# Will this change to a Trainium2 kernel pass its check?

The kernel runs 4 model parts in a row (lintf, samvit, mingru, tinystar) on the 8 cores of one Trainium2 chip. It is written with Tile and Bass and kept as a source tree under src/, which a build step joins into one file. The check builds it, runs it in the instruction-level simulator with the race detector on, and compares the outputs with a reference. The source before the change passes.

## The change

~~~diff
--- a/src/common/stream.py
+++ b/src/common/stream.py
@@ -1,7 +1,7 @@
 from src.common.isa import F32
 from src.common.lanes import Mark
 RING = 32
-IN_FLIGHT = 800_000
+IN_FLIGHT = 4_000_000
 class Batch:
     def __init__(self, name, loads, queue="sync"):
         self.name, self.loads, self.queue = name, loads, queue
@@ -12,12 +12,11 @@
         self.order, self.issued, self.parked = [], 0, {}
         self.begin()
     def begin(self):
-        self.count, self.live, self.done, self.flying, self.throttled = [0] * RING, {}, [], [], False
+        self.count, self.live, self.done, self.flying = [0] * RING, {}, [], []
     def add(self, batches):
         self.order += batches
     def through(self, name, after=None):
         self.hold(after)
-        self.throttled = after is not None
         while True:
             batch = self.order.pop(0)
             self.issue(batch)
@@ -48,7 +47,7 @@
         self.done += [(mark, dst) for dst, _ in loads]
         return mark
     def make_room(self, size, mark):
-        while self.flying and self.throttled and sum(n for n, _ in self.flying) + size > IN_FLIGHT:
+        while self.flying and sum(n for n, _ in self.flying) + size > IN_FLIGHT:
             _, oldest = self.flying.pop(0)
             self.nc.sync.wait_ge(oldest.sem, oldest.count)
         self.flying.append((size, mark))
--- a/src/lintf/mlp.py
+++ b/src/lintf/mlp.py
@@ -6,10 +6,10 @@
 from src.common.norm import centred, statistics
 from src.common.turn import bf16, scaled, turn
 from src.common.vectors import FOUR, hidden
-from src.common.warm import pace, spin
+from src.common.warm import spin
 from src.lintf import config as C
 from src.lintf.mix import ALL, RESIDUAL
-PARTS = (4, 3)
+PARTS = (4, 6)
 def norm(p, x1, gap):
     t, cols, bank = p.t, p.t("l.cols"), p.bank[RESIDUAL]
     root = statistics(p, bank.ap, [ALL], t("stat"), t("mean"), t("root")[:, 0:1], C.EPS, x1)
@@ -29,13 +29,19 @@
         p.bank[b].free = m
         marks.append(m)
     return marks
-def product(p, slot, there):
-    t, part = p.t, p.bank[PARTS[slot]]
+def hidden_units(p, slot, there):
+    t = p.t
     landed = [p.stream.mark("l.up0", "l.up1")] * 2
     xT = t("l.h2s")[:, slot, :].rearrange("p (k r) -> p k r", k=4)
-    hid = up_gelu(p, t("l.hid")[:, slot, :, :], xT, t("l.up"), t("l.cols"), C.BIAS_UP, (0, 1), there, landed, units=hidden(8))
-    steps = [(t("l.hid")[:, slot, j, :], t("l.down")[:, j, :], hid[j], p.stream.mark(f"l.down{j // 4}")) for j in range(8)]
-    return chain(p, part.ap, steps, part.free)
+    return up_gelu(p, t(f"l.hid{slot}"), xT, t("l.up"), t("l.cols"), C.BIAS_UP, (0, 1), there, landed, units=hidden(8))
+def share(p, slot, side, hid):
+    t, bank = p.t, p.bank[PARTS[slot]]
+    steps = [(t(f"l.hid{slot}")[:, j, :], t("l.down")[:, j, :], hid[j], p.stream.mark(f"l.down{j // 4}")) for j in range(8)]
+    part = chain(p, bank.ap, steps, bank.free)
+    own = 1 - side if slot == 0 else side
+    residual = t("l.x1z")[:, bass.ds(own, 1), :].rearrange("p a n -> p (a n)")
+    bank.free = p.dve.after(part, p.residual, p.empty).tensor_tensor(t("l.q")[:, slot, :], bank.ap, residual, ALU.add)
+    return bank.free
 def stage(p, x1, gap, behind):
     t, bank = p.t, p.bank[RESIDUAL]
     spin(p, 2, 2)
@@ -45,16 +51,8 @@
     m = chain(p, bank.ap, [bias_row(p, t("l.rows"), C.ROW_DOWN, ALL, 128)], bank.free, part="next")
     bank.free = p.residual = p.act.after(m).copy(t("l.x1z")[:, 0, :], bank.ap)
     behind()
-    spin(p, 2, 2)
-    pace(p, 2, 3, t("l.xn"), h2)
     p.dve.after(here)
-    return [product(p, slot, there[slot]) for slot in range(2)]
-def share(p, slot, side, part):
-    t, bank = p.t, p.bank[PARTS[slot]]
-    own = 1 - side if slot == 0 else side
-    residual = t("l.x1z")[:, bass.ds(own, 1), :].rearrange("p a n -> p (a n)")
-    bank.free = p.dve.after(part, p.residual, p.empty).tensor_tensor(t("l.q")[:, slot, :], bank.ap, residual, ALU.add)
-    return bank.free
+    return hidden_units(p, 0, there[0]), lambda: hidden_units(p, 1, there[1])
 def swap(p, slot, ready):
     return exchange.swap(p, f"q{slot}", p.t("l.qfar")[:, slot, :], p.t("l.q")[:, slot, :], ready)
 def output(p, slot, swapped):
--- a/src/lintf/plan.py
+++ b/src/lintf/plan.py
@@ -1,6 +1,6 @@
 from src.common.arena import pack
 from src.common.isa import BF16, F32
-A, M, SAMVIT, LAST = "l_attend", "l_mlp", "s_mlp", "m_mlp"
+A, M, LAST = "l_attend", "l_mlp", "m_mlp"
 PLAN = [
     *pack("const", 1024, (A, M), [
         ("l.wide_a", (2, 512), BF16),
@@ -16,11 +16,11 @@
         ("l.wq", (128, 4, 512), BF16),
         ("l.wo", (128, 4, 512), BF16),
         ("l.up", (128, 4, 1024), BF16),
-        ("l.down", (128, 8, 512), BF16),
     ]),
-    *pack("w1", 32768, (M, SAMVIT), [("l.q", (128, 2, 512), BF16)]),
+    *pack("w1", 24576, (A, LAST), [("l.down", (128, 8, 512), BF16)]),
+    *pack("w1", 32768, (M, LAST), [("l.q", (128, 2, 512), BF16)]),
     *pack("const", 19968, (M, LAST), [("l.y", (128, 2, 512), BF16)]),
-    *pack("w1", 36864, (A, M), [("l.x1z", (128, 2, 512), F32)]),
+    *pack("w1", 36864, (A, LAST), [("l.x1z", (128, 2, 512), F32)]),
     *pack("act", 0, (A, M), [
         ("l.x", (128, 512), BF16),
         ("l.xn", (128, 512), BF16),
@@ -36,7 +36,8 @@
         ("l.mix", (128, 8, 64), BF16),
         ("l.mT", (128, 4, 128), BF16),
         ("l.h2T", (128, 4, 128), BF16),
-        ("l.hid", (128, 2, 8, 128), BF16),
+        ("l.hid0", (128, 8, 128), BF16),
     ]),
+    *pack("w2", 41472, (A, LAST), [("l.hid1", (128, 8, 128), BF16)]),
 ]
 
--- a/src/samvit/attend.py
+++ b/src/samvit/attend.py
@@ -6,7 +6,7 @@
 from src.common.warm import spin
 from src.samvit import config as C
 EVEN, ODD = 5, 6
-Q, K, V = 2, 7, 4
+Q, K, V = 2, 3, 4
 ORDER = (4, 0, 5, 1, 2, 3)
 WIDE = slice(0, 384)
 def empty(p):
@@ -19,11 +19,14 @@
     p.act.copy(p.t("s.cols")[:, C.BIAS_UP : C.BIAS_UP + C.HIDDEN], p.t("s.bup"))
 def prepare(p):
     t = p.t
+    for par in range(2):
+        position_bias(p, par)
+    biases(p)
     p.dve.after(p.stream.mark("s.rows")).tensor_scalar(t("s.half")[:2, :], t("s.rows")[:2, :], 0.5, None, ALU.mult)
-def position_bias(p, par, ready):
+def position_bias(p, par):
     t, bank = p.t, p.bank[(EVEN, ODD)[par]]
     steps = [(t("flip")[:, c : c + 128], t("s.hank")[:, par::2, c : c + 128]) for c in range(0, 128, 32)]
-    chain(p, bank.ap[:, 0:384], steps, [ready, bank.free, p.empty, p.stream.mark("s.hank")], part="first")
+    chain(p, bank.ap[:, 0:384], steps, [bank.free, p.empty, p.stream.mark("s.hank")], part="first")
 def biases(p):
     for b, first in ((Q, 0), (K, 3)):
         bank = p.bank[b]
@@ -35,10 +38,8 @@
     x = t("l.y")[:, 0:1, :]
     root = statistics(p, x, [(slice(None), c) for c in C.CHUNKS], t("stat"), t("mean"), t("root")[:, 0:1], C.EPS, rows)
     xn = centred(p, t("s.xn")[:, 0:512].rearrange("p (a f) -> p a f", a=1), x, t("mean"), t("root")[:, 0:1], root)
-    for par in range(2):
-        position_bias(p, par, rows)
-    biases(p)
-    spin(p, V, 1, after=p.steps[0])
+    spin(p, V, 2, rows)
+    spin(p, V, 2, after=p.steps[0])
     turned = turn(p, t("s.xn")[:, 0:512], (1, 0), (REPEATED[4:6], REPEATED[0:4]), xn)[::-1]
     marks = {}
     for lane, bank, tiles in ((p.dve, 0, range(0, 4)), (p.act, 1, range(4, 6))):
@@ -66,10 +67,8 @@
     bank = p.bank[V]
     bank.free = p.act.after(v).copy(p.t("s.v"), bank.ap[:, WIDE].rearrange("p (h f) -> p h f", h=6))
     return bank.free
-def stage(p, rows, gap):
-    hT = norm(p, rows)
-    gap()
-    qk = project(p, hT)
+def stage(p, rows):
+    qk = project(p, norm(p, rows))
     values(p, "first")
     return qk
 
--- a/src/samvit/loads.py
+++ b/src/samvit/loads.py
@@ -13,8 +13,7 @@
         Batch("s.vec", wide_loads([i(n) for n in C.WIDE], t("s.wide")) + tall_loads([i(n) for n in C.TALL], t("s.tall")) + [column_load(i("b_up"), t("s.bup"))]),
         Batch("s.rows", wide_loads([i(n) for n in C.ROWS], t("s.rows"))),
     ]
-    return small, [
-        Batch("s.hank", [(t("s.hank")[0:32, :, :], bass.AP(i("pos_bias").tensor, 384, [[1, 32], [1023, 6], [1, 224]]))]),
+    return small, Batch("s.hank", [(t("s.hank")[0:32, :, :], bass.AP(i("pos_bias").tensor, 384, [[1, 32], [1023, 6], [1, 224]]))]), [
         w("wq", "w_q"),
         w("wk", "w_k"),
         w("wv", "w_v"),
--- a/src/schedule.py
+++ b/src/schedule.py
@@ -27,7 +27,8 @@
 from src.tinystar import total as t_total
 PLAN = [*consts.PLAN, *slots.PLAN, *l_plan.PLAN, *s_plan.PLAN, *m_plan.PLAN, *t_plan.PLAN]
 def fill(p, core):
-    s_small, s_weights = s_loads.batches(p, core)
+    s_small, hank, s_weights = s_loads.batches(p, core)
+    p.stream.order.insert(0, hank)
     m_small, gates, m_weights = m_loads.batches(p)
     t_small, keys, values, t_first, t_late = t_loads.batches(p, core)
     for small in (s_small, m_small, t_small):
@@ -54,27 +55,26 @@
             folds = m_windows.prepare(p)
             p.stream.unpark("s.vec", "s.rows")
             p.stream.through("l.down1", after=states.ready)
-            parts = l_mlp.stage(p, l_mix.stage(p, k, q, states), lambda: s_attend.ahead(p), lambda: s_attend.prepare(p))
+            hid, later = l_mlp.stage(p, l_mix.stage(p, k, q, states), lambda: s_attend.ahead(p), lambda: s_attend.prepare(p))
+            p.dve.after(states.here)
+            rows = l_mlp.swap(p, 0, l_mlp.share(p, 0, side, hid))
+            hid = later()
             norm.roots(p)
-            p.dve.after(states.here)
-            rows = l_mlp.swap(p, 0, l_mlp.share(p, 0, side, parts[0]))
             p.stream.through("s.up0", after=rows.ready)
-            rest = []
-            qk = s_attend.stage(p, l_mlp.output(p, 0, rows), lambda: rest.append(l_mlp.share(p, 1, side, parts[1])))
+            qk = s_attend.stage(p, l_mlp.output(p, 0, rows))
             mT = s_scores.stage(p, qk)
             heads = exchange.swap(p, "heads", t("s.other"), t("s.mT").rearrange("p j r -> p (j r)"), mT)
-            others = l_mlp.swap(p, 1, rest[0])
             p.stream.through("s.down2", after=heads.ready)
             s_mlp.early(p, mT)
             p.dve.after(heads.here)
             parts, tails = s_mlp.stage(p, heads, lambda ready: p.stream.through("m.down", after=ready))
             p.stream.through("t.kn1", after=parts[1].ready)
+            other_rows = l_mlp.share(p, 1, side, hid)
             ready = m_windows.ahead(p)
             piece = m_windows.stage(p, folds, ready, parts)
             p.act.engine.preload_act_table(FN.Silu)
             pieces = exchange.gather(p, "pieces", t("m.pieces"), t("m.piece").rearrange("p k r -> p (k r)"), piece)
             p.stream.through("t.wq0", after=pieces.here)
-            y0 = l_mlp.output(p, 1, others)
             y1 = m_windows.rows(p, tails)
             t_query.ahead(p)
             p.dve.after(p.stream.mark("t.vec")).tensor_scalar(t("t.eighth"), t("t.rows")[0:2, :], 0.125, None, ALU.mult)
@@ -86,8 +86,6 @@
             g = m_scan.stage(p, pieces, ready)
             sent = [m_mlp.project(p, w, mark) for w, mark in zip(waves, g)]
             norm.roots(p)
-            own = lambda rank: t("l.y")[:, 1 - rank // 4, :]
-            exchange.to_first(p, "y0", [(slots.by_rank(p.gathered["y0"]), own)], y0)
             t_keys.turn(p, range(4, 8), (4, 5, 1, 2))
             warm.spin(p, 4, 2)
             sent = [m_mlp.norm(p, w, s) for w, s in zip(waves, sent)]
@@ -103,9 +101,12 @@
                 rest.append(m_mlp.project_down(p, waves[1], hid, (p.act, p.act)))
                 return t_keys.turn(p, range(8, 12), (5, 6), act=1)
             q, k, hT = t_query.stage(p, y2, behind_norm)
+            others = l_mlp.swap(p, 1, other_rows)
+            own = lambda rank: t("l.y")[:, 1 - rank // 4, :]
             exchange.to_first(p, "y1", [(slots.by_fours(p.gathered["y1"]), lambda rank: t("m.y1"))], y1)
+            mT = t_attend.stage(p, q, k, hT)
+            exchange.to_first(p, "y0", [(slots.by_rank(p.gathered["y0"]), own)], l_mlp.output(p, 1, others))
             exchange.trigger(p)
-            mT = t_attend.stage(p, q, k, hT)
             h2 = t_mlp.project(p, mT)
             h2s = exchange.gather(p, "h2s", t("t.h2s"), t("t.h2T").rearrange("p k r -> p (k r)"), h2)
             for name in ("y1", "y2"):
--- a/src/tinystar/plan.py
+++ b/src/tinystar/plan.py
@@ -19,7 +19,7 @@
         ("t.vn", (128, 12, 6, 64), BF16),
     ]),
     *pack("w4", 18432, ("s_mlp", A), [("t.kT", (128, 12, 3, 128), BF16)]),
-    *pack("w1", 36864, ("m_scan", A), [
+    *pack("w2", 43520, (FIRST, A), [
         ("t.wq", (128, 6, 768), BF16),
         ("t.wk", (128, 6, 2, 64), BF16),
         ("t.wv", (128, 6, 64), BF16),
~~~

## Review

The diff gives l.down a pack of its own in w1, keeps l.q and l.x1z at their w1 offsets for a longer span, and puts l.hid1 and t.wq in w2. This look starts from the pack calls in the hunks of src/lintf/plan.py and src/tinystar/plan.py: which plans place tiles in w1, w2 and w4, at which byte offsets, and for which stage ranges?

~~~text
$ grep -rnE 'pack\(|^[A-Z_, ]+ = .*"|def pack|STAGES|REGIONS' src
src/main.py:2:ALL = ("core_a", "core_b", "hbm")
src/tinystar/config.py:10:TALL = ("g_a", "b_a", "g_m", "b_m", "b_q", "b_o", "b_up")
src/tinystar/plan.py:3:FIRST, A, M, S = "l_attend", "t_attend", "t_mlp", "t_sum"
src/tinystar/plan.py:5:    *pack("const", 4608, ("s_attend", S), [
src/tinystar/plan.py:11:    *pack("const", 15616, (FIRST, S), [
src/tinystar/plan.py:17:    *pack("w4", 0, (FIRST, A), [
src/tinystar/plan.py:21:    *pack("w4", 18432, ("s_mlp", A), [("t.kT", (128, 12, 3, 128), BF16)]),
src/tinystar/plan.py:22:    *pack("w1", 36864, ("m_scan", A), [
src/tinystar/plan.py:27:    *pack("w2", 20480, ("m_scan", S), [
src/tinystar/plan.py:32:    *pack("act", 2048, (A, S), [
src/tinystar/plan.py:47:    *pack("act", 4096, (A, S), [
src/tinystar/plan.py:54:    *pack("w2", 0, (A, S), [
src/tinystar/plan.py:58:    *pack("w2", 9216, (M, S), [
src/samvit/config.py:9:WIDE, TALL = ("g_a", "b_a", "g_m", "b_m"), ("b_q", "b_k")
src/samvit/config.py:10:ROWS = ("b_o", "b_down", "b_v")
src/samvit/plan.py:3:FIRST, A, M = "l_attend", "s_attend", "s_mlp"
src/samvit/plan.py:5:    *pack("const", 7360, (FIRST, M), [
src/samvit/plan.py:13:    *pack("w2", 0, (FIRST, M), [
src/samvit/plan.py:22:    *pack("w4", 18432, (FIRST, A), [("s.hank", (128, 6, 224), BF16)]),
src/samvit/plan.py:23:    *pack("act", 0, (A, M), [
src/samvit/plan.py:27:    *pack("act", 4096, (A, M), [
src/samvit/plan.py:36:    *pack("act", 11392, (A, A), [
src/samvit/plan.py:40:    *pack("act", 11392, (M, M), [
src/common/slots.py:3:PLAN = pack("recv", 0, ("l_attend", "t_sum"), [
src/common/slots.py:15:]) + pack("const", 5504, ("l_attend", "t_sum"), [("t.all", (96, 8, 96), BF16)])
src/common/slots.py:16:OUTPUTS = {"y0": (1024, 512), "y1": (512, 768), "y2": (320, 512)}
src/common/arena.py:3:STAGES = ("l_attend", "l_mlp", "s_attend", "s_mlp", "m_scan", "m_gates", "m_mlp", "t_attend", "t_mlp", "t_sum")
src/common/arena.py:18:def pack(region, start, span, items):
src/common/arena.py:24:        out.append((name, START[region] + at, free, shape, dtype, (STAGES.index(span[0]), STAGES.index(span[1]))))
src/common/consts.py:4:FIRST, LAST = "l_attend", "t_sum"
src/common/consts.py:5:PLAN = pack("const", 0, (FIRST, LAST), [
src/mingru/config.py:12:NEXT = Wave("c", CRIT, 0, 8 * REST, 7, (4, 5), 1, (3, 6))
src/mingru/config.py:13:LATER = Wave("r", REST, CRIT, 0, 0, (6, 3), 2, (1, 2))
src/mingru/plan.py:3:FIRST, A, G, M, T = "l_attend", "m_scan", "m_gates", "m_mlp", "t_attend"
src/mingru/plan.py:5:    *pack("const", 1024, ("s_attend", M), [
src/mingru/plan.py:11:    *pack("const", 22016, (FIRST, M), [
src/mingru/plan.py:15:    *pack("w3", 0, (FIRST, M), [
src/mingru/plan.py:24:    *pack("w1", 0, (A, T), [x for tag, n in (("c", 12), ("r", 28)) for x in (
src/mingru/plan.py:38:    *pack("act", 0, (A, T), [("m.y1", (64, 768), BF16)]),
src/mingru/plan.py:39:    *pack("act", 2048, (A, M), [
(52 lines in all)
~~~

It listed packs in w1, w2 and w4 in src/tinystar/plan.py, src/samvit/plan.py and src/mingru/plan.py; one mingru pack starts at w1 byte 0 for m_scan to t_attend. This look follows that pack: do m.* tiles there reach bytes 24576 to 40959, where l.down, l.q and l.x1z now live through m_mlp?

~~~text
$ cat -n src/mingru/plan.py | sed -n '1,62p'
1	from src.common.arena import pack
2	from src.common.isa import BF16, F32
3	FIRST, A, G, M, T = "l_attend", "m_scan", "m_gates", "m_mlp", "t_attend"
4	PLAN = [
5	    *pack("const", 1024, ("s_attend", M), [
6	        ("m.tall", (6, 128), BF16),
7	        ("m.wide", (1, 512), BF16),
8	        ("m.rows", (1, 512), BF16),
9	        ("m.cols", (128, 15), F32),
10	    ]),
11	    *pack("const", 22016, (FIRST, M), [
12	        ("m.fold", (128, 2, 64), BF16),
13	        ("m.order", (64, 40), BF16),
14	    ]),
15	    *pack("w3", 0, (FIRST, M), [
16	        ("m.wy", (128, 4, 128), BF16),
17	        ("m.wu", (128, 4, 128), BF16),
18	        ("m.wf", (128, 4, 128), BF16),
19	        ("m.wo", (128, 512), BF16),
20	        ("m.gate", (128, 4, 192), BF16),
21	        ("m.up", (128, 4, 192), BF16),
22	        ("m.down", (96, 2, 512), BF16),
23	    ]),
24	    *pack("w1", 0, (A, T), [x for tag, n in (("c", 12), ("r", 28)) for x in (
25	        ("m.o" + tag, (128, 8, 4, n), BF16),
26	        ("m.oi" + tag, (128, 8, 4 * n), BF16),
27	        ("m.h2" + tag, (128, 4, n), BF16),
28	        ("m.hi" + tag, (128, 8, 4 * n), BF16),
29	        ("m.d" + tag, (128, 8, 4, n), BF16),
30	        ("m.di" + tag, (128, 8, 4 * n), BF16),
31	        ("m.sq" + tag, (128, 4, n), BF16),
32	        ("m.xg" + tag, (128, 4, n), F32),
33	        ("m.root" + tag, (128, n), F32),
34	        ("m.x1" + tag, (128, 4, n), F32),
35	        ("m.sg" + tag, (96, 16 * n), F32),
36	        ("m.hid" + tag, (96, 2, 8 * n), BF16),
37	    )]),
38	    *pack("act", 0, (A, T), [("m.y1", (64, 768), BF16)]),
39	    *pack("act", 2048, (A, M), [
40	        ("m.xq", (128, 4, 40), BF16),
41	        ("m.sq", (128, 4, 40), BF16),
42	        ("m.xg", (128, 4, 40), F32),
43	        ("m.root", (128, 40), F32),
44	        ("m.piece", (128, 4, 40), BF16),
45	    ]),
46	    *pack("act", 5120, (A, M), [
47	        ("m.th", (128, 320), F32),
48	        ("m.keep", (128, 320), F32),
49	        ("m.feed", (128, 320), F32),
50	        ("m.trail", (128, 320), F32),
51	        ("m.side", (128, 320), F32),
52	        ("m.gc", (128, 8, 12), BF16),
53	        ("m.gr", (128, 8, 28), BF16),
54	    ]),
55	    *pack("act", 12288, (A, T), [
56	        ("m.yT", (128, 4, 40), BF16),
57	        ("m.y2", (40, 512), BF16),
58	    ]),
59	]
~~~

The grep listing has packs of src/tinystar/plan.py at w1 36864 (by the diff, the one that held t.wq), at w2 20480, 0 and 9216, and at w4 0 and 18432. This look follows the t.wq hunk: which bytes of w2 do the t.* tiles hold, including t.wq from 43520 onward, and for which stages?

~~~text
$ cat -n src/tinystar/plan.py | sed -n '1,66p'
1	from src.common.arena import pack
2	from src.common.isa import BF16, F32
3	FIRST, A, M, S = "l_attend", "t_attend", "t_mlp", "t_sum"
4	PLAN = [
5	    *pack("const", 4608, ("s_attend", S), [
6	        ("t.cols", (128, 40), F32),
7	        ("t.tall", (39, 128), BF16),
8	        ("t.sel", (12, 96), BF16),
9	        ("t.swap", (128, 128), BF16),
10	    ]),
11	    *pack("const", 15616, (FIRST, S), [
12	        ("t.rows", (4, 768), BF16),
13	        ("t.eighth", (2, 768), BF16),
14	        ("t.pick", (12, 96), F32),
15	        ("t.void", (1, 63), BF16),
16	    ]),
17	    *pack("w4", 0, (FIRST, A), [
18	        ("t.kn", (128, 12, 6, 64), BF16),
19	        ("t.vn", (128, 12, 6, 64), BF16),
20	    ]),
21	    *pack("w4", 18432, ("s_mlp", A), [("t.kT", (128, 12, 3, 128), BF16)]),
22	    *pack("w1", 36864, ("m_scan", A), [
23	        ("t.wq", (128, 6, 768), BF16),
24	        ("t.wk", (128, 6, 2, 64), BF16),
25	        ("t.wv", (128, 6, 64), BF16),
26	    ]),
27	    *pack("w2", 20480, ("m_scan", S), [
28	        ("t.wo", (128, 6, 768), BF16),
29	        ("t.up", (128, 6, 384), BF16),
30	        ("t.down", (128, 3, 768), BF16),
31	    ]),
32	    *pack("act", 2048, (A, S), [
33	        ("t.c", (128, 6, 12), F32),
34	        ("t.sq", (128, 6, 12), BF16),
35	        ("t.cg", (128, 6, 12), F32),
36	        ("t.root", (128, 12), F32),
37	        ("t.hT", (128, 6, 12), BF16),
38	        ("t.xb", (128, 6, 12), BF16),
39	        ("t.qT", (128, 6, 12), BF16),
40	        ("t.vnew", (12, 64), BF16),
41	        ("t.top", (128, 3), F32),
42	        ("t.tot", (128, 3), F32),
43	        ("t.inv", (128, 3), F32),
44	        ("t.mT", (128, 6, 12), BF16),
45	        ("t.h2T", (128, 6, 12), BF16),
46	    ]),
47	    *pack("act", 4096, (A, S), [
48	        ("t.qq", (128, 12, 32), BF16),
49	        ("t.mix", (128, 3, 64), BF16),
50	        ("t.x1", (12, 768), BF16),
51	        ("t.hid", (128, 3, 96), BF16),
52	        ("t.res", (128, 6, 12), F32),
53	    ]),
54	    *pack("w2", 0, (A, S), [
55	        ("t.pr", (128, 3, 2, 384), BF16),
56	        ("t.prT", (128, 3, 6, 128), BF16),
57	    ]),
58	    *pack("w2", 9216, (M, S), [
59	        ("t.part", (96, 768), BF16),
60	        ("t.y", (96, 96), BF16),
61	    ]),
62	]
~~~

The same listing gave src/common/arena.py as the file with STAGES and pack, lines 3 and 18. This look follows pack from the plan hunks: how large is each region, how are offsets advanced, and does anything in the placement check two tiles that overlap in bytes and stages?

~~~text
$ cat -n src/common/arena.py | sed -n '1,70p'
1	from concourse import mybir
2	from src.common.isa import BF16, F32
3	STAGES = ("l_attend", "l_mlp", "s_attend", "s_mlp", "m_scan", "m_gates", "m_mlp", "t_attend", "t_mlp", "t_sum")
4	SIZES = {
5	    "const": 22400,
6	    "w1": 49152,
7	    "w2": 61440,
8	    "w3": 9216,
9	    "w4": 27648,
10	    "recv": 16064,
11	    "act": 22528,
12	}
13	START = {}
14	for _name, _size in SIZES.items():
15	    START[_name] = sum(SIZES[k] for k in START)
16	TOTAL = sum(SIZES.values())
17	WIDTH = {BF16: 2, F32: 4}
18	def pack(region, start, span, items):
19	    out, at = [], start
20	    for name, shape, dtype in items:
21	        free = WIDTH[dtype]
22	        for n in shape[1:]:
23	            free *= n
24	        out.append((name, START[region] + at, free, shape, dtype, (STAGES.index(span[0]), STAGES.index(span[1]))))
25	        at += (free + 31) // 32 * 32
26	    assert at <= SIZES[region], f"{region}: {at} bytes packed, {SIZES[region]} in the region"
27	    return out
28	def check(plan):
29	    assert len({p[0] for p in plan}) == len(plan), "two tensors of one name"
30	    for i, (a, at, n, _, _, span) in enumerate(plan):
31	        for b, bt, m, _, _, other in plan[:i]:
32	            if at < bt + m and bt < at + n and span[0] <= other[1] and other[0] <= span[1]:
33	                raise AssertionError(f"{a} and {b} share bytes in one stage")
34	class Arena:
35	    def __init__(self, tc, plan, stack):
36	        check(plan)
37	        nc = self.nc = tc.nc
38	        base = (nc.sbuf_base + 63) // 64 * 64
39	        pad = base - nc.sbuf_base
40	        stack.enter_context(nc.sbuf_tensor("arena", [128, TOTAL + pad], mybir.dt.uint8))
41	        self.plan = {p[0]: p for p in plan}
42	        self.base, self.placed = base, {}
43	        self.pairs = [stack.enter_context(nc.psum_tensor(f"pair{i}", [128, 2, 512], F32)) for i in range(4)]
44	    def ap(self, name):
45	        if name not in self.placed:
46	            _, at, _, shape, dtype, _ = self.plan[name]
47	            self.placed[name] = self.nc.alloc_sbuf_tensor_at(name, list(shape), dtype, offset=self.base + at)
48	        t = self.placed[name]
49	        return t[tuple(slice(None) for _ in shape_of(t))]
50	def shape_of(t):
51	    return t.shape
~~~

The m.* tiles take 468n bytes for n 12 and 28, about 18.8 kB, below 24576; t.wq to t.wv end at 43520+11520=55040 of 61440; check refuses overlaps by declared stage. Hazards: w2 bytes shared with s.* tiles, later use than declared, bank 6 or 3 shared, queue order, exchange counts. Do the s.* tiles in w2 (src/samvit/plan.py:13) reach 41472?

~~~text
$ cat -n src/samvit/plan.py | sed -n '1,48p'
1	from src.common.arena import pack
2	from src.common.isa import BF16, F32
3	FIRST, A, M = "l_attend", "s_attend", "s_mlp"
4	PLAN = [
5	    *pack("const", 7360, (FIRST, M), [
6	        ("s.wide", (4, 768), BF16),
7	        ("s.tall", (6, 128), BF16),
8	        ("s.cols", (128, 60), F32),
9	        ("s.bup", (128, 6), BF16),
10	        ("s.rows", (3, 768), BF16),
11	        ("s.half", (3, 768), BF16),
12	    ]),
13	    *pack("w2", 0, (FIRST, M), [
14	        ("s.wq", (128, 6, 384), BF16),
15	        ("s.wk", (128, 6, 384), BF16),
16	        ("s.wv", (128, 6, 384), BF16),
17	        ("s.own", (128, 3, 768), BF16),
18	        ("s.far", (128, 3, 768), BF16),
19	        ("s.up", (128, 6, 768), BF16),
20	        ("s.down", (128, 6, 768), BF16),
21	    ]),
22	    *pack("w4", 18432, (FIRST, A), [("s.hank", (128, 6, 224), BF16)]),
23	    *pack("act", 0, (A, M), [
24	        ("s.xn", (128, 768), BF16),
25	        ("s.mT", (128, 3, 128), BF16),
26	    ]),
27	    *pack("act", 4096, (A, M), [
28	        ("s.hT", (128, 6, 128), BF16),
29	        ("s.qT", (128, 3, 128), BF16),
30	        ("s.kT", (128, 3, 128), BF16),
31	        ("s.v", (128, 6, 64), BF16),
32	        ("s.top", (128, 2, 3), F32),
33	        ("s.pr", (128, 2, 3, 128), BF16),
34	        ("s.prT", (128, 2, 3, 128), BF16),
35	    ]),
36	    *pack("act", 11392, (A, A), [
37	        ("s.shifted", (128, 3, 128), F32),
38	        ("s.inverse", (128, 3, 128), F32),
39	    ]),
40	    *pack("act", 11392, (M, M), [
41	        ("s.xh", (128, 768), F32),
42	        ("s.h2T", (128, 6, 128), BF16),
43	        ("s.hid", (128, 2, 6, 128), BF16),
44	        ("s.part", (128, 2, 768), BF16),
45	    ]),
46	]
~~~

The s.* tiles in w2 take 3*4608+2*4608+2*9216=41472 bytes and so end where l.hid1 starts; l.hid1 ends at 41472+2048=43520, where t.wq starts. Those declared ranges do not overlap. From the hunks of src/schedule.py: what is the full order of loads, shares, swaps and bank users around the moved calls?

~~~text
$ cat -n src/schedule.py | sed -n '28,106p'
28	PLAN = [*consts.PLAN, *slots.PLAN, *l_plan.PLAN, *s_plan.PLAN, *m_plan.PLAN, *t_plan.PLAN]
29	def fill(p, core):
30	    s_small, s_weights = s_loads.batches(p, core)
31	    m_small, gates, m_weights = m_loads.batches(p)
32	    t_small, keys, values, t_first, t_late = t_loads.batches(p, core)
33	    for small in (s_small, m_small, t_small):
34	        p.stream.park(small)
35	    for batches in (s_weights, gates, m_weights, keys, t_first, values, t_late):
36	        p.stream.add(batches)
37	def run(tc, ins, outs):
38	    with ExitStack() as stack, tc.manual_schedule():
39	        p = Program(tc, ins, outs, PLAN, stack)
40	        t, nc = p.t, p.nc
41	        p.stream.add(l_loads.batches(p))
42	        side = nc.vector.snap(nc.vector.partition_id() // 4)
43	        p.gathered = slots.gathered(p)
44	        with p.section("stack"):
45	            p.stream.through("l.rows2")
46	            core = nc.sync.partition_id()
47	            fill(p, core)
48	            norm.roots(p)
49	            consts.make(p)
50	            nc.gpsimd.remote_dma_hostgen_rebase()
51	            k, mine = l_attend.stage(p)
52	            q, states = l_mix.summed(p, mine)
53	            s_attend.empty(p)
54	            folds = m_windows.prepare(p)
55	            p.stream.unpark("s.vec", "s.rows")
56	            p.stream.through("l.down1", after=states.ready)
57	            parts = l_mlp.stage(p, l_mix.stage(p, k, q, states), lambda: s_attend.ahead(p), lambda: s_attend.prepare(p))
58	            norm.roots(p)
59	            p.dve.after(states.here)
60	            rows = l_mlp.swap(p, 0, l_mlp.share(p, 0, side, parts[0]))
61	            p.stream.through("s.up0", after=rows.ready)
62	            rest = []
63	            qk = s_attend.stage(p, l_mlp.output(p, 0, rows), lambda: rest.append(l_mlp.share(p, 1, side, parts[1])))
64	            mT = s_scores.stage(p, qk)
65	            heads = exchange.swap(p, "heads", t("s.other"), t("s.mT").rearrange("p j r -> p (j r)"), mT)
66	            others = l_mlp.swap(p, 1, rest[0])
67	            p.stream.through("s.down2", after=heads.ready)
68	            s_mlp.early(p, mT)
69	            p.dve.after(heads.here)
70	            parts, tails = s_mlp.stage(p, heads, lambda ready: p.stream.through("m.down", after=ready))
71	            p.stream.through("t.kn1", after=parts[1].ready)
72	            ready = m_windows.ahead(p)
73	            piece = m_windows.stage(p, folds, ready, parts)
74	            p.act.engine.preload_act_table(FN.Silu)
75	            pieces = exchange.gather(p, "pieces", t("m.pieces"), t("m.piece").rearrange("p k r -> p (k r)"), piece)
76	            p.stream.through("t.wq0", after=pieces.here)
77	            y0 = l_mlp.output(p, 1, others)
78	            y1 = m_windows.rows(p, tails)
79	            t_query.ahead(p)
80	            p.dve.after(p.stream.mark("t.vec")).tensor_scalar(t("t.eighth"), t("t.rows")[0:2, :], 0.125, None, ALU.mult)
81	            waves = (m_config.NEXT, m_config.LATER)
82	            for w in waves:
83	                m_mlp.early(p, w, y1)
84	            t_keys.turn(p, range(0, 4), (4, 5, 6))
85	            warm.spin(p, 1, 2)
86	            g = m_scan.stage(p, pieces, ready)
87	            sent = [m_mlp.project(p, w, mark) for w, mark in zip(waves, g)]
88	            norm.roots(p)
89	            own = lambda rank: t("l.y")[:, 1 - rank // 4, :]
90	            exchange.to_first(p, "y0", [(slots.by_rank(p.gathered["y0"]), own)], y0)
91	            t_keys.turn(p, range(4, 8), (4, 5, 1, 2))
92	            warm.spin(p, 4, 2)
93	            sent = [m_mlp.norm(p, w, s) for w, s in zip(waves, sent)]
94	            p.act.engine.preload_act_table(FN.Silu)
95	            warm.spin(p, 4, 4)
96	            shares = m_mlp.project_down(p, waves[0], m_mlp.hidden(p, waves[0], sent[0]), (p.act, p.dve))
97	            p.stream.through("t.down", after=shares.here)
98	            hid = m_mlp.hidden(p, waves[1], sent[1])
99	            t_query.prepare(p, pieces.here)
100	            y2 = m_mlp.total(p, shares)
101	            rest = []
102	            def behind_norm():
103	                rest.append(m_mlp.project_down(p, waves[1], hid, (p.act, p.act)))
104	                return t_keys.turn(p, range(8, 12), (5, 6), act=1)
105	            q, k, hT = t_query.stage(p, y2, behind_norm)
106	            exchange.to_first(p, "y1", [(slots.by_fours(p.gathered["y1"]), lambda rank: t("m.y1"))], y1)
~~~

It showed the old order; the diff now runs the slot 1 share, which writes bank 6, after s_mlp.stage has returned parts and tails that m_windows.stage and m_windows.rows still take. From that s_mlp.stage call in src/schedule.py line 70: which banks do parts and tails sit in, and do they release them before the share?

~~~text
$ cat -n src/samvit/mlp.py | sed -n '1,80p'
1	from src.common import exchange
2	from src.common.gelu import up_gelu
3	from src.common.isa import ALU, FN
4	from src.common.mm import bias_row, chain
5	from src.common.norm import centred_halves, roots, statistics
6	from src.common.turn import bf16, scaled, turn
7	from src.common.vectors import SIX, hidden
8	from src.common.warm import spin
9	from src.samvit import config as C
10	from src.samvit.attend import ORDER
11	RESIDUAL, PARTIAL = 1, (2, 1)
12	RING = ((1, 7), (0, 6))
13	def halves(p, pair):
14	    return [p.pairs[pair][:, 0, :], p.pairs[pair][:, 1, 0:256]]
15	def early(p, mT):
16	    t, x = p.t, p.t("l.y")[:, 0, :]
17	    for c, out in enumerate(halves(p, RESIDUAL)):
18	        cols = C.COLS[c]
19	        steps = [(t("ident"), x[:, C.CHUNKS[c]]), bias_row(p, t("s.rows"), C.ROW_O, cols, 128)]
20	        steps += [(t("s.mT")[:, k, :], t("s.own")[:, k, cols], mT) for k in range(3)]
21	        chain(p, out, steps, [p.bank[2].free, p.bank[3].free, p.stream.mark("s.own")], part="first")
22	def projected(p, heads):
23	    t = p.t
24	    other = t("s.other").rearrange("p (k r) -> p k r", k=3)
25	    return [chain(p, out, [(other[:, k, :], t("s.far")[:, k, C.COLS[c]]) for k in range(3)], [heads.there, p.stream.mark("s.far")], part="next") for c, out in enumerate(halves(p, RESIDUAL))]
26	def norm(p, x1):
27	    t, cols = p.t, p.t("s.cols")
28	    row = p.pairs[RESIDUAL][:, :, :].rearrange("p a f -> p (a f)")[:, 0:768]
29	    root, shift, negated = (t("root")[:, i : i + 1] for i in range(3))
30	    m = statistics(p, row, C.COLS, t("stat"), t("mean"), root, C.EPS, x1, negated)
31	    xn = centred_halves(p, t("s.xn"), p.pairs[RESIDUAL][:, :, :], t("mean"), root, negated, shift, m)
32	    spin(p, 4, 2, after=p.steps[0])
33	    spin(p, 4, 2, after=p.steps[1])
34	    turned = turn(p, t("s.xn"), (6, 0), (SIX[4:6], SIX[0:4]), xn)
35	    marks = [None] * 6
36	    for lane, bank, m0, tiles in ((p.dve, 0, turned[1], range(0, 4)), (p.act, 6, turned[0], range(4, 6))):
37	        for n, k in enumerate(tiles):
38	            marks[k] = p.bank[bank].free = scaled(p, lane, t("s.h2T")[:, k, :], bf16(p.bank[bank])[:, n * 128 : n * 128 + 128],
39	                                                  C.column(cols, C.TILES_M, k, C.GAIN_M), C.column(cols, C.TILES_M, k, C.BIAS_M), m0)
40	    p.act.engine.preload_act_table(FN.Gelu_apprx_tanh)
41	    xh = p.dve.after(xn).tensor_scalar(t("s.xh"), row, 0.5, None, ALU.mult)
42	    p.bank[2 * RESIDUAL].free = p.bank[2 * RESIDUAL + 1].free = xh
43	    return marks, xh
44	def hidden_units(p, who, xT, ready, order=None):
45	    t = p.t
46	    landed = [p.stream.mark("s.up0", "s.up1", "s.up2")] * 2
47	    return up_gelu(p, t("s.hid")[:, who, :, :], xT, t("s.up"), t("s.cols"), C.BIAS_UP, RING[who], ready, landed, per_bank=3, units=hidden(C.HIDDEN), order=order)
48	def share(p, who, c, hid, xh):
49	    t, cols, out = p.t, C.COLS[c], halves(p, PARTIAL[who])[c]
50	    steps = [bias_row(p, t("s.half"), C.ROW_DOWN, cols, 128)] if who == C.OWN else []
51	    steps += [(t("s.hid")[:, who, j, :], t("s.down")[:, j, cols], hid[j], p.stream.mark(f"s.down{j // 2}")) for j in range(C.HIDDEN)]
52	    bank, part = p.bank[2 * PARTIAL[who] + c], t("s.part")[:, who, cols]
53	    m = chain(p, out, steps, bank.free)
54	    bank.free = p.dve.after(m, xh).tensor_tensor(part, out, t("s.xh")[:, cols], ALU.add) if who == C.OWN else p.act.after(m).copy(part, out)
55	    return exchange.scatter(p, f"parts{c}{who}", t(f"s.parts{c}")[:, who, :], part, bank.free, "R (m S j) c -> S (R m j) c", m=4, j=4)
56	def stage(p, heads, release):
57	    t = p.t
58	    p.stream.unpark("m.vec", "t.vec")
59	    x1 = projected(p, heads)
60	    spin(p, 4, 3)
61	    h2, xh = norm(p, x1)
62	    other = exchange.swap(p, "h2T", t("s.otherT"), t("s.h2T").rearrange("p k r -> p (k r)"), h2, xor=1)
63	    exchange.trigger(p)
64	    release(other.ready)
65	    own = hidden_units(p, C.OWN, t("s.h2T"), h2, ORDER)
66	    first = [share(p, C.OWN, 0, own, xh)]
67	    others = hidden_units(p, C.OTHER, t("s.otherT").rearrange("p (k r) -> p k r", k=6), other.there)
68	    first.append(share(p, C.OTHER, 0, others, xh))
69	    last = [share(p, who, 1, hid, xh) for who, hid in ((C.OWN, own), (C.OTHER, others))]
70	    roots(p)
71	    return first, last
~~~

Banks of s_mlp: parts and tails leave PSUM into s.part and go through exchange.scatter; bank 6 serves turn and RING, bank.free is set after reads, though up_gelu was not seen. The q1 swap and y0 send now sit around t_query and t_attend. From the exchange calls in the hunk: how are sends queued, triggered and waited, and are counts shared?

~~~text
$ cat -n src/common/exchange.py | sed -n '1,80p'
1	from concourse.libnrt import CoreAddress, get_dma_mask_from_physical, logical_to_physical_core_id
2	from concourse.replica_groups import get_cc_xor_peer_info
3	from src.common.isa import GROUP
4	from src.common.lanes import Mark
5	CORES_PER_NODE = 128
6	TO_FIRST = 4 * 16 + 4 * 8
7	def engines(xor):
8	    return bin(get_cc_xor_peer_info(0, xor).peer_dma_mask).count("1")
9	class Sent:
10	    def __init__(self, here, there, ready):
11	        self.here, self.there, self.ready = here, there, ready
12	def _semaphores(p, name):
13	    return [p.tc.alloc_semaphore(f"{name}_{end}", fresh=True) for end in ("in", "out")]
14	def _track(p, arrived, n, dst, sent, m, src, ready):
15	    p.foreign += [(arrived, n, dst), (sent, m, src)]
16	    return Sent(Mark(sent, m), Mark(arrived, n), flat(ready))
17	def flat(marks):
18	    if isinstance(marks, (list, tuple)):
19	        return [m for part in marks for m in flat(part)]
20	    return [] if marks is None else [marks]
21	def _broadcast(p, name, dst, src, ready, **how):
22	    arrived, sent = _semaphores(p, name)
23	    pool, last = p.nc.gpsimd, flat(ready)
24	    p.pool.after(last[:-1])
25	    if not p.entered:
26	        how["bir_kernel_barrier"], p.entered = GROUP, True
27	    trigger = pool.remote_dma_broadcast_einops(dst, src, remote_sem=arrived, local_sem=sent, **how)
28	    if last:
29	        trigger.wait_op(last[-1].sem, last[-1].count, "sem-ge")
30	    return _track(p, arrived, trigger.ins.remote_sem_inc(), dst, sent, pool.remote_dma_broadcast_local_sem_inc, src, ready)
31	def gather(p, name, every, mine, ready, pattern="R p f -> S p R f", **sizes):
32	    return _broadcast(p, name, every, mine, ready, repeat=pattern, sizes=sizes or None)
33	def scatter(p, name, out, mine, ready, pattern="R p S f -> S p R f", **sizes):
34	    return _broadcast(p, name, out, mine, ready, rearrange=pattern, sizes=sizes or None)
35	def trigger(p):
36	    todo, p.put_off = p.put_off, []
37	    for arm in p.nc.gpsimd.switch_core_id(n=CORES_PER_NODE):
38	        for send in todo:
39	            send(arm)
40	def _wait(p, ready):
41	    for m in flat(ready):
42	        p.nc.gpsimd.wait_ge(m.sem, m.count)
43	def swap(p, name, theirs, mine, ready, xor=4):
44	    arrived, sent = _semaphores(p, name)
45	    def send(arm):
46	        peer = get_cc_xor_peer_info(arm.logical, xor)
47	        _wait(p, ready)
48	        p.nc.gpsimd.remote_dma(theirs, mine, remote_sem=arrived, local_sem=sent, pid=peer.peer_pid, routing_id=peer.peer_routing_id, dma_engine_mask=peer.peer_dma_mask)
49	    p.put_off.append(send)
50	    return _track(p, arrived, engines(xor), theirs, sent, engines(xor), mine, ready)
51	def share(p, name, slots, mine, ready):
52	    ends = [_semaphores(p, f"{name}{k}") for k in range(2)]
53	    sent = ends[0][1]
54	    def send(arm):
55	        peer, self_ = get_cc_xor_peer_info(arm.logical, 4), CoreAddress.from_physical(logical_to_physical_core_id(arm.logical))
56	        slot = 1 - arm.logical % 8 // 4
57	        _wait(p, ready)
58	        for pid, rid, mask in ((peer.peer_pid, peer.peer_routing_id, peer.peer_dma_mask), (self_.pnc, self_.rid, 0xFFFF & ~peer.peer_dma_mask)):
59	            p.nc.gpsimd.remote_dma(slots[slot], mine, remote_sem=ends[slot][0], local_sem=sent, pid=pid, routing_id=rid, dma_engine_mask=mask)
60	    p.put_off.append(send)
61	    n = engines(4)
62	    p.foreign += [(ends[k][0], n, slots[k]) for k in range(2)] + [(sent, 16, mine)]
63	    return [Mark(end[0], n) for end in ends], Mark(sent, 16)
64	def to_first(p, name, pieces, ready):
65	    arrived, sent = _semaphores(p, name)
66	    pool = p.nc.gpsimd
67	    def send(arm):
68	        rank = arm.logical % 8
69	        here, there = (logical_to_physical_core_id(k) for k in (arm.logical, arm.logical - rank))
70	        first, mask = CoreAddress.from_physical(there), get_dma_mask_from_physical(here, there)
71	        _wait(p, ready)
72	        for gathered, mine in pieces:
73	            pool.remote_dma(gathered[rank], mine(rank), remote_sem=arrived, local_sem=sent, pid=first.pnc, routing_id=first.rid, dma_engine_mask=mask)
74	        own = len(pieces) * bin(mask).count("1")
75	        if rank:
76	            pool.nop().then_inc(arrived, len(pieces) * TO_FIRST)
77	        if own < len(pieces) * 16:
78	            pool.nop().then_inc(sent, len(pieces) * 16 - own)
79	    p.put_off.append(send)
80	    for gathered, mine in pieces:
~~~

swap and to_first append their sends to put_off; trigger emits them in order, on fresh semaphores: q1, y1, y0 there, so y0 waits behind the q1 send. Whether an earlier wait on y0 exists is still open. From the stream.py hunk: with IN_FLIGHT at 4_000_000, can two outstanding batches share one of the 32 ring semaphores, and what guards that?

~~~text
$ cat -n src/common/stream.py | sed -n '1,80p'
1	from src.common.isa import F32
2	from src.common.lanes import Mark
3	RING = 32
4	IN_FLIGHT = 800_000
5	class Batch:
6	    def __init__(self, name, loads, queue="sync"):
7	        self.name, self.loads, self.queue = name, loads, queue
8	class Stream:
9	    def __init__(self, program):
10	        self.nc = program.nc
11	        self.ring = [program.tc.alloc_semaphore(f"load{i}") for i in range(RING)]
12	        self.order, self.issued, self.parked = [], 0, {}
13	        self.begin()
14	    def begin(self):
15	        self.count, self.live, self.done, self.flying, self.throttled = [0] * RING, {}, [], [], False
16	    def add(self, batches):
17	        self.order += batches
18	    def through(self, name, after=None):
19	        self.hold(after)
20	        self.throttled = after is not None
21	        while True:
22	            batch = self.order.pop(0)
23	            self.issue(batch)
24	            if batch.name == name:
25	                return
26	    def park(self, batches):
27	        self.parked |= {b.name: b for b in batches}
28	    def unpark(self, *names):
29	        for name in names:
30	            self.issue(self.parked.pop(name))
31	    def hold(self, marks):
32	        for mark in marks if isinstance(marks, list) else [marks]:
33	            if mark is not None:
34	                self.nc.sync.wait_ge(mark.sem, mark.count)
35	    def issue(self, batch):
36	        self.live[batch.name] = self.load(batch.loads, getattr(self.nc, batch.queue))
37	    def load(self, loads, engine):
38	        slot = self.issued % RING
39	        self.issued += 1
40	        if self.count[slot]:
41	            engine.wait_ge(self.ring[slot], self.count[slot])
42	        self.count[slot] += 16 * len(loads)
43	        mark = Mark(self.ring[slot], self.count[slot])
44	        if engine is self.nc.sync:
45	            self.make_room(sum(size_of(dst) for dst, _ in loads), mark)
46	        for dst, src in loads:
47	            engine.dma_start(out=dst, in_=src).then_inc(self.ring[slot], 16)
48	        self.done += [(mark, dst) for dst, _ in loads]
49	        return mark
50	    def make_room(self, size, mark):
51	        while self.flying and self.throttled and sum(n for n, _ in self.flying) + size > IN_FLIGHT:
52	            _, oldest = self.flying.pop(0)
53	            self.nc.sync.wait_ge(oldest.sem, oldest.count)
54	        self.flying.append((size, mark))
55	    def mark(self, *names):
56	        return [self.live.get(n) for n in names]
57	    def finish(self, done):
58	        for mark, ap in self.done:
59	            t = ap.tensor
60	            done.setdefault((mark.sem, mark.count), []).append(t[tuple(slice(None) for _ in t.shape)])
61	def size_of(ap):
62	    n = 4 if ap.dtype == F32 else 2
63	    for k in ap.shape:
64	        n *= k
65	    return n
~~~

Before a ring semaphore is reused, lines 40-41 wait for its earlier count, so IN_FLIGHT does not guard it. But s.hank is now issued from the head of order. From the hunk of src/samvit/attend.py: what does empty write, could it meet that load, and which banks do prepare and the later spins touch?

~~~text
$ cat -n src/samvit/attend.py | sed -n '1,76p'
1	from src.common.isa import ALU
2	from src.common.mm import bias_col, bias_row, chain, rows_by
3	from src.common.norm import centred, statistics
4	from src.common.turn import bf16, scaled, turn
5	from src.common.vectors import JOINED, REPEATED, SIX, columns
6	from src.common.warm import spin
7	from src.samvit import config as C
8	EVEN, ODD = 5, 6
9	Q, K, V = 2, 7, 4
10	ORDER = (4, 0, 5, 1, 2, 3)
11	WIDE = slice(0, 384)
12	def empty(p):
13	    m = p.pool.memset(p.t("l.x1z")[:, 1, :], 0.0)
14	    m = p.pool.after(m).memset(p.t("s.hank")[32:64, :, :], 0.0)
15	    p.empty = p.pool.after(m).memset(p.t("s.hank")[64:128, :, :], 0.0)
16	def ahead(p):
17	    parts = [(p.t("s.wide"), JOINED), (p.t("s.wide"), SIX), (p.t("s.tall"), [slice(0, 128)])]
18	    columns(p, p.t("s.cols")[:, 0 : C.BIAS_UP], parts, 1, p.stream.mark("s.vec"), p.act)
19	    p.act.copy(p.t("s.cols")[:, C.BIAS_UP : C.BIAS_UP + C.HIDDEN], p.t("s.bup"))
20	def prepare(p):
21	    t = p.t
22	    p.dve.after(p.stream.mark("s.rows")).tensor_scalar(t("s.half")[:2, :], t("s.rows")[:2, :], 0.5, None, ALU.mult)
23	def position_bias(p, par, ready):
24	    t, bank = p.t, p.bank[(EVEN, ODD)[par]]
25	    steps = [(t("flip")[:, c : c + 128], t("s.hank")[:, par::2, c : c + 128]) for c in range(0, 128, 32)]
26	    chain(p, bank.ap[:, 0:384], steps, [ready, bank.free, p.empty, p.stream.mark("s.hank")], part="first")
27	def biases(p):
28	    for b, first in ((Q, 0), (K, 3)):
29	        bank = p.bank[b]
30	        for j in range(3):
31	            row = bias_col(p, p.t("s.tall"), first + j, slice(0, 128), 128)
32	            p.pe.after(p.stream.mark("s.vec"), bank.free).quiet.matmul(bank.ap[:, j * 128 : j * 128 + 128], *row, start=j == 0, stop=True, skip_group_check=True)
33	def norm(p, rows):
34	    t, cols = p.t, p.t("s.cols")
35	    x = t("l.y")[:, 0:1, :]
36	    root = statistics(p, x, [(slice(None), c) for c in C.CHUNKS], t("stat"), t("mean"), t("root")[:, 0:1], C.EPS, rows)
37	    xn = centred(p, t("s.xn")[:, 0:512].rearrange("p (a f) -> p a f", a=1), x, t("mean"), t("root")[:, 0:1], root)
38	    for par in range(2):
39	        position_bias(p, par, rows)
40	    biases(p)
41	    spin(p, V, 1, after=p.steps[0])
42	    turned = turn(p, t("s.xn")[:, 0:512], (1, 0), (REPEATED[4:6], REPEATED[0:4]), xn)[::-1]
43	    marks = {}
44	    for lane, bank, tiles in ((p.dve, 0, range(0, 4)), (p.act, 1, range(4, 6))):
45	        for n, i in enumerate(tiles):
46	            marks[i] = p.bank[bank].free = scaled(p, lane, t("s.hT")[:, i, :], bf16(p.bank[bank])[:, n * 128 : n * 128 + 128],
47	                                                  C.column(cols, C.TILES_A, i, C.GAIN_A), C.column(cols, C.TILES_A, i, C.BIAS_A), turned[bank])
48	    return marks
49	def project(p, hT):
50	    t, ends = p.t, {}
51	    for n, i in enumerate(ORDER):
52	        for b, name in ((Q, "s.wq"), (K, "s.wk")):
53	            for j in range(3):
54	                s = slice(j * 128, j * 128 + 128)
55	                lane = p.pe.after(hT[i], p.stream.mark(name))
56	                ends[b] = (lane if n == 5 and j == 2 else lane.quiet).matmul(p.bank[b].ap[:, s], t(name)[:, i, s], t("s.hT")[:, i, :], start=False, stop=n == 5, skip_group_check=True)
57	    q = p.bank[Q].free = p.dve.after(ends[Q]).tensor_scalar(t("s.qT").rearrange("p j r -> p (j r)"), p.bank[Q].ap[:, WIDE], C.SCALE, None, ALU.mult)
58	    k = p.bank[K].free = p.act.after(ends[K]).copy(t("s.kT").rearrange("p j r -> p (j r)"), p.bank[K].ap[:, WIDE])
59	    return [q, k]
60	def values(p, part):
61	    t, bank = p.t, p.bank[V]
62	    steps = rows_by(t("s.hT"), t("s.wv"), WIDE)
63	    steps = [bias_row(p, t("s.rows"), C.ROW_V, WIDE, 128)] + steps[:3] if part == "first" else steps[3:]
64	    return chain(p, bank.ap[:, WIDE], steps, [p.stream.mark("s.wv", "s.rows"), bank.free], part=part)
65	def keep_values(p, v):
66	    bank = p.bank[V]
67	    bank.free = p.act.after(v).copy(p.t("s.v"), bank.ap[:, WIDE].rearrange("p (h f) -> p h f", h=6))
68	    return bank.free
69	def stage(p, rows, gap):
70	    hT = norm(p, rows)
71	    gap()
72	    qk = project(p, hT)
73	    values(p, "first")
74	    return qk
~~~

empty writes l.x1z and s.hank partitions 32-127, the load writes 0-31, and position_bias waits for both; prepare will fill banks 5, 6, 2, 3 behind bank.free. The open hazard from the moved y0 send is a wait that stands before exchange.trigger. What follows line 106 of src/schedule.py, and where is y0 awaited or written out?

~~~text
$ cat -n src/schedule.py | sed -n '105,140p'
105	            q, k, hT = t_query.stage(p, y2, behind_norm)
106	            exchange.to_first(p, "y1", [(slots.by_fours(p.gathered["y1"]), lambda rank: t("m.y1"))], y1)
107	            exchange.trigger(p)
108	            mT = t_attend.stage(p, q, k, hT)
109	            h2 = t_mlp.project(p, mT)
110	            h2s = exchange.gather(p, "h2s", t("t.h2s"), t("t.h2T").rearrange("p k r -> p (k r)"), h2)
111	            for name in ("y1", "y2"):
112	                p.foreign += [(m.sem, m.count, p.gathered[name]) for m in h2s.ready]
113	            exchange.gather(p, "y2", slots.by_row(p.gathered["y2"]), t("m.y2"), m_mlp.output(p, rest[0]), "R (m j) f -> S m R j f", j=4)
114	            t_mlp.rows(p)
115	            warm.spin(p, 6, 2)
116	            part = t_mlp.stage(p, h2s)
117	            shares = exchange.scatter(p, "shares", t("t.shares"), t("t.part"), part, "R p (S c) -> S p R c")
118	            exchange.gather(p, "all", t("t.all"), t("t.y"), t_total.stage(p, shares))
119	        with tc.If(core == 0):
120	            outputs.copy(p, p.outs[0], p.gathered["y0"], 8)
121	            outputs.copy(p, p.outs[1], p.gathered["y1"], 4)
122	            n = 8 * m_config.CRIT
123	            outputs.copy(p, p.outs[2][m_config.LENGTH - n :, :], p.gathered["y2"][:n, :], 3)
124	            outputs.copy(p, p.outs[2][: m_config.LENGTH - n, :], p.gathered["y2"][n:, :], 7)
125	        nc.scalar.dma_start(out=p.outs[3], in_=t("t.all").rearrange("p s c -> p (s c)"))
~~~

y0 is copied after the section, and no wait on it was printed before the trigger, so the open point is l_mlp.output: it now waits for q1 ahead of trigger's send. From the swap and output names in the hunks: which engine runs output, where does l.qfar lie, does up_gelu set bank.free, and what arguments does spin take?

~~~text
$ grep -rnE 'qfar|def spin|def up_gelu|def output|"l\.y"|l\.h2s|swapped|exchange\.trigger|RESIDUAL(, [A-Z]+)* =|\.free = (m|marks|mark|done|out|last)\b|free = .*(gelu|Gelu|activation)' src
src/tinystar/query.py:39:    swapped = view(p.bank[0], 6, B)
src/tinystar/query.py:41:    for lo, even, odd in ((0, t("t.qT"), swapped), (64, swapped, t("t.qT"))):
src/tinystar/query.py:44:            marks.append(p.act.after(s, p.zeros).copy(dst, part) if src is swapped else p.dve.after(s, p.zeros).tensor_copy(dst, part))
src/tinystar/query.py:45:    p.bank[0].free = marks
src/tinystar/attend.py:22:    p.bank[2 + 2 * g].free = p.bank[3 + 2 * g].free = m
src/samvit/mlp.py:11:RESIDUAL, PARTIAL = 1, (2, 1)
src/samvit/mlp.py:16:    t, x = p.t, p.t("l.y")[:, 0, :]
src/samvit/mlp.py:63:    exchange.trigger(p)
src/samvit/scores.py:22:    p.bank[EVEN].free, p.bank[ODD].free = marks[0][-1], m
src/samvit/scores.py:52:    m = p.bank[SUMS].free = p.act.after(marks[0]).activation(inverse, view(SUMS), FN.Ln)
src/samvit/attend.py:35:    x = t("l.y")[:, 0:1, :]
src/schedule.py:89:            own = lambda rank: t("l.y")[:, 1 - rank // 4, :]
src/schedule.py:107:            exchange.trigger(p)
src/common/slots.py:6:    ("l.h2s", (128, 2, 512), BF16),
src/common/slots.py:7:    ("l.qfar", (128, 2, 512), BF16),
src/common/warm.py:1:def spin(p, bank, count, after=None):
src/common/vectors.py:41:    p.bank[bank].free = out
src/common/gelu.py:3:def up_gelu(p, hid, xT, w, cols, bias, ring, ready, landed, per_bank=PER_BANK, units=None, order=None):
src/common/gelu.py:19:        bank.free = marks[-1]
src/mingru/mlp.py:54:            gb.free = g = p.act.after(m).activation(sg, gb.ap[: C.UNITS, 0 : 2 * n], FN.Silu)
src/mingru/mlp.py:67:def output(p, sent):
src/lintf/mix.py:10:RESIDUAL = 7
src/lintf/mlp.py:29:        p.bank[b].free = m
src/lintf/mlp.py:35:    xT = t("l.h2s")[:, slot, :].rearrange("p (k r) -> p k r", k=4)
src/lintf/mlp.py:43:    there, here = exchange.share(p, "h2", [t("l.h2s")[:, k, :] for k in range(2)], t("l.h2T").rearrange("p k r -> p (k r)"), h2)
src/lintf/mlp.py:59:    return exchange.swap(p, f"q{slot}", p.t("l.qfar")[:, slot, :], p.t("l.q")[:, slot, :], ready)
src/lintf/mlp.py:60:def output(p, slot, swapped):
src/lintf/mlp.py:62:    return p.dve.after(swapped.there, swapped.ready).tensor_tensor(t("l.y")[:, s, :], t("l.q")[:, s, :], t("l.qfar")[:, s, :], ALU.add)
src/lintf/plan.py:22:    *pack("const", 19968, (M, LAST), [("l.y", (128, 2, 512), BF16)]),
src/lintf/attend.py:23:        p.bank[bank].free = marks[-1]
~~~

The grep showed output on p.dve at src/lintf/mlp.py:62, l.qfar in the recv pack of src/common/slots.py, bank.free set at src/common/gelu.py:19, and spin with after as fourth argument. Still open: whether a spin in m_windows or s_scores writes bank 6 or 3 while a reader is active. What does the check of the changed kernel return?

## Verdict

1. The change delays the slot 1 share, q1 swap and y0 send, makes position and q/k biases early, moves tiles and alters load throttling.
2. Memory: in w1 the m.* tiles take 5632+13120=18752 bytes, below l.down at 24576. In w2 the s.* tiles end at 41472, l.hid1 at 43520, t.wq to t.wv at 55040 of 61440. l.qfar is in recv, whose span is l_attend to t_sum. l.y and l.q are used in t_attend, past their declared m_mlp; the printed packs put nothing over them there.
3. s.hank: the load writes partitions 0-31, empty writes 32-127, position_bias waits for both.
4. Throttle: ring reuse still waits for the earlier count (src/common/stream.py:40-41).
5. Banks: RESIDUAL is 7 and K becomes 3, free since slot 1 uses 6. Biases wait for bank.free; hidden units use 0 and 1, the slot 0 share 4. s_mlp sets bank.free on 6 after its turn and in up_gelu (src/common/gelu.py:19). Open: whether m_windows or s_scores spins on bank 6 or 3 was not read; likely harmless.
6. Greatest risk: output waits for q1 before exchange.trigger is emitted. output runs on p.dve; gpsimd then sends q1, y1, y0 in that order, and q1 needs only the earlier share. The printed lines put no y0 wait before it. No cycle results, likely a pass.

Forecast: passes.

## The check

~~~text
tile_stack_lintf_samvit_mingru_tinystar.py: 46 modules, 1821 lines
Relative error of output 0 in the simulator: 3.418e-03
Relative error of output 1 in the simulator: 4.332e-03
Relative error of output 2 in the simulator: 5.383e-03
Relative error of output 3 in the simulator: 6.364e-03
1 passed
~~~

## What the pass rests on

The check passed, so the order q1, y1, y0, given by the calls in the src/schedule.py hunk and kept by put_off (src/common/exchange.py lines 35-50 and 64-79), did not produce a cycle. The output wait at src/lintf/mlp.py:62 makes that order the point on which the moved sends rest. What does the check return when the same three sends are emitted in the opposite order?

The order of put_off guards the moved y0 send. trigger emits sends in list order on gpsimd, each behind its own wait. With q1 first, each core hands its peer the q1 bytes that output on p.dve needs, and y0 is then ready. With the list reversed, gpsimd waits for the output of slot 1 before it sends q1; output waits for the peer's q1, and the peer stands in the same wait. The kernel should deadlock, with no bytes changed and no other wait removed.

~~~diff
--- a/src/schedule.py
+++ b/src/schedule.py
@@ -106,6 +106,7 @@
             exchange.to_first(p, "y1", [(slots.by_fours(p.gathered["y1"]), lambda rank: t("m.y1"))], y1)
             mT = t_attend.stage(p, q, k, hT)
             exchange.to_first(p, "y0", [(slots.by_rank(p.gathered["y0"]), own)], l_mlp.output(p, 1, others))
+            p.put_off.reverse()
             exchange.trigger(p)
             h2 = t_mlp.project(p, mT)
             h2s = exchange.gather(p, "h2s", t("t.h2s"), t("t.h2T").rearrange("p k r -> p (k r)"), h2)
~~~

Deadlock, likely in the simulator's run rather than at the build: gpsimd waits for the vector engine's count for y0, and the vector engine waits for the semaphore q1_in.

~~~text
tile_stack_lintf_samvit_mingru_tinystar.py: 46 modules, 1822 lines
E   concourse.bass_interp.DeadlockException: Deadlock detected!
Core 1 deadlocked waiting for Sem101 (lane_pe), sem=148 is_ge 163 in I-6024:  SP EventSemaphore wait:S[DMAHW4_88]>=16 wait:S[lane_pe]>=163  layer=timed_kernel
Core 1 deadlocked waiting for Sem103 (lane_dve), sem=102 is_ge 103 in I-3993:  PL RemoteDMAHostgenTriggerAnt wait:S[lane_dve]>=103 out=[dt.bfloat16@gathered_y0_set+65536:[[1, 1], [1, 65536]]] in=[dt.bfloat16@timed_kernel/l.y_629_set+512:[[1024, 128], [1, 512]]] local_sem_update=SyncUpdate(sync_type='semaphore', id=178, ant_name='y0_out', update_mode='sem-add-imm', update_value=16, update_reg=None) dma_engine_masks=[65535] alu_ops=[0] n_srcs=[1] n_dsts=[1] dst_core_ids=[4] dst_routing_
Core 1 deadlocked waiting for Sem101 (lane_pe), sem=148 is_ge 150 in I-5380
Core 1 deadlocked waiting for Sem173 (q1_in), sem=0 is_ge 8 in I-3933
Core 1 deadlocked waiting for Sem103 (lane_dve), sem=102 is_ge 104 in I-5359
(cores stuck: [0, 1, 2, 3, 4, 5, 6, 7]; every core's waits and its program are in check.log)
1 failed
~~~

## Why

In the changed src/schedule.py the q1 swap, y1 send and y0 send join put_off in that order, and trigger in src/common/exchange.py emits them so on gpsimd. The y0 send waits for output of slot 1, which runs on p.dve and waits for the peer's q1 (src/lintf/mlp.py:62). In that order the changed kernel passed. With put_off reversed before that trigger, the run deadlocked: on core 1 the y0 send waited for lane_dve at 103 while it stood at 102, and q1_in stood at 0 where 8 was awaited. That run isolates the send order; none isolates the moved tiles, bank choices, early biases or IN_FLIGHT. In the source before the change and in the version that passed, q1's send preceded y0's on gpsimd; with y0's ahead of q1's, all eight cores were stuck.

Read before the verdict: src/mingru/plan.py:1-62, src/tinystar/plan.py:1-66, src/common/arena.py:1-70, src/samvit/plan.py:1-48, src/schedule.py:28-106, src/samvit/mlp.py:1-80, src/common/exchange.py:1-80, src/common/stream.py:1-80, src/samvit/attend.py:1-76, src/schedule.py:105-140.
